# Will this change to a Trainium2 kernel pass its check?

The kernel runs 4 model parts in a row (lintf, samvit, mingru, tinystar) on the 8 cores of one Trainium2 chip. It is written with Tile and Bass and kept as a source tree under src/, which a build step joins into one file. The check builds it, runs it in the instruction-level simulator with the race detector on, and compares the outputs with a reference. The source before the change passes.

## The change

~~~diff
--- a/src/samvit/attend.py
+++ b/src/samvit/attend.py
@@ -47,7 +47,7 @@
     v = chain(p, vb.ap[:, 0:384], rows_by(t("s.hT"), t("s.wv"), slice(0, 384)) + [bias_row(p, t("s.rows"), C.ROW_V, slice(0, 384), 128)])
     v = p.dve.after(v).tensor_copy(t("s.v"), vb.ap[:, 0:384].rearrange("p (h f) -> p h f", h=6))
     vb.free = v
-    p.stream.through("s.up2", after=hT[0])
+    p.stream.through("s.down0", after=hT[0])
     return [q, k], v
 def stage(p, side):
     return project(p, norm(p, side))
--- a/src/samvit/mlp.py
+++ b/src/samvit/mlp.py
@@ -43,7 +43,7 @@
     x1 = projected(p, heads)
     spin(p, 4, 6)
     h2, xh = norm(p, x1)
-    p.stream.through("t.vec", after=h2[0])
+    p.stream.through("t.kn", after=h2[0])
     hid = up_gelu(p, t("s.hid"), t("s.h2T"), t("s.up"), t("s.cols"), C.BIAS_UP, (0, 1, 6, 7), h2, [p.stream.mark("s.up0", "s.up1", "s.up2")] * 3)
     for c, out in enumerate(halves(p, PARTIAL)):
         steps = [bias_row(p, t("s.half"), C.ROW_DOWN, C.COLS[c], 128)]
--- a/src/schedule.py
+++ b/src/schedule.py
@@ -68,7 +68,7 @@
             part = s_mlp.stage(p, heads)
             exchange.to_first(p, "y0", [(p.gathered["y0"], t("l.pair")[:, 1, :])], None)
             halves = exchange.scatter(p, "halves", t("s.halves"), t("s.part"), part, "R (m S j) c -> S (R m j) c", m=4, j=4)
-            p.stream.through("t.kn", after=halves.here)
+            p.stream.through("m.gate", after=halves.here)
         with p.section("mingru_tinystar"):
             p.act.engine.preload_act_table(FN.Silu)
             piece, y1 = m_windows.stage(p, None)
@@ -91,14 +91,14 @@
             h2 = t_mlp.project(p, mT)
             h2s = exchange.gather(p, "h2s", t("t.h2s"), t("t.h2T").rearrange("p k r -> p (k r)"), h2)
             warm.spin(p, 6, 10)
-            p.stream.hold(h2s.here)
+            part = t_mlp.stage(p, h2s)
+            shares = exchange.scatter(p, "shares", t("t.shares"), t("t.part"), part, "R p (S c) -> S p R c")
+            p.stream.hold(shares.here)
+            exchange.gather(p, "all", t("t.all"), t("t.y"), t_total.stage(p, shares))
         with tc.If(core == 0):
             outputs.by_rank(p, p.outs[0], p.gathered["y0"])
             outputs.by_fours(p, p.outs[1], p.gathered["y1"], 0, 16, 0)
             outputs.by_fours(p, p.outs[2], p.gathered["y2"], 7, 3, 0)
             outputs.by_fours(p, p.outs[2], p.gathered["y2"], 0, 7, 3)
-        with p.section("tinystar_mlp"):
-            shares = exchange.scatter(p, "shares", t("t.shares"), t("t.part"), t_mlp.stage(p, h2s), "R p (S c) -> S p R c")
-            exchange.gather(p, "all", t("t.all"), t("t.y"), t_total.stage(p, shares))
         nc.scalar.dma_start(out=p.outs[3], in_=t("t.all").rearrange("p s c -> p (s c)"))
 
~~~

## Review

The diff moves three stream.through cut points and, in src/schedule.py, replaces stream.hold(h2s.here) and moves the tinystar MLP out of its own section, ahead of the core 0 outputs. What does the whole schedule around those hunks look like: which sections, streams and outputs surround the moved statements?

~~~text
$ cat -n src/schedule.py | sed -n '20,99p'
20	from src.tinystar import attend as t_attend
21	from src.tinystar import keys as t_keys
22	from src.tinystar import loads as t_loads
23	from src.tinystar import mlp as t_mlp
24	from src.tinystar import plan as t_plan
25	from src.tinystar import query as t_query
26	from src.tinystar import total as t_total
27	PLAN = [*consts.PLAN, *slots.PLAN, *l_plan.PLAN, *s_plan.PLAN, *m_plan.PLAN, *t_plan.PLAN]
28	def fill(p, core):
29	    first, second = s_loads.batches(p, core)
30	    m_own, m_late = m_loads.batches(p)
31	    vec, kn, vn, t_first, t_late = t_loads.batches(p, core)
32	    for batches in (first, second, m_own[1:], m_own[:1], [vec, kn], m_late, t_first, [vn], t_late):
33	        p.stream.add(batches)
34	def ahead(p):
35	    ready = m_scan.ahead(p)
36	    t_query.ahead(p)
37	    p.dve.tensor_scalar(p.t("t.eighth"), p.t("t.rows")[0:2, :], 0.125, None, ALU.mult)
38	    return ready
39	def run(tc, ins, outs):
40	    with ExitStack() as stack, tc.manual_schedule():
41	        p = Program(tc, ins, outs, PLAN, stack)
42	        t, nc = p.t, p.nc
43	        p.stream.add(l_loads.batches(p))
44	        side = nc.vector.snap(nc.vector.partition_id() // 4)
45	        p.gathered = slots.gathered(p)
46	        with p.section("lintf"):
47	            p.stream.through("l.rows2")
48	            core = nc.sync.partition_id()
49	            fill(p, core)
50	            consts.make(p)
51	            nc.gpsimd.remote_dma_hostgen_rebase()
52	            k, mine = l_attend.stage(p)
53	            states = exchange.gather(p, "states", t("l.states"), t("l.mine").rearrange("p j f -> p (j f)"), mine)
54	            p.stream.through("s.rows", after=states.here)
55	            y = l_mlp.stage(p, l_mix.stage(p, k, states))
56	            warm.spin(p, 0, 10)
57	            rows = exchange.swap(p, "rows", t("l.pair")[:, 0, :], t("l.pair")[:, 1, :], y)
58	            p.stream.through("s.far", after=rows.here)
59	        with p.section("samvit"):
60	            s_attend.ahead(p)
61	            s_attend.prepare(p)
62	            qk, v = s_attend.stage(p, side)
63	            m_windows.prepare(p)
64	            mT = s_scores.stage(p, qk, v)
65	            heads = exchange.swap(p, "heads", t("s.other"), t("s.mT").rearrange("p j r -> p (j r)"), mT)
66	            p.stream.through("s.down1", after=heads.here)
67	            s_mlp.early(p, mT)
68	            part = s_mlp.stage(p, heads)
69	            exchange.to_first(p, "y0", [(p.gathered["y0"], t("l.pair")[:, 1, :])], None)
70	            halves = exchange.scatter(p, "halves", t("s.halves"), t("s.part"), part, "R (m S j) c -> S (R m j) c", m=4, j=4)
71	            p.stream.through("t.kn", after=halves.here)
72	        with p.section("mingru_tinystar"):
73	            p.act.engine.preload_act_table(FN.Silu)
74	            piece, y1 = m_windows.stage(p, None)
75	            pieces = exchange.gather(p, "pieces", t("m.pieces"), t("m.piece").rearrange("p k r -> p (k r)"), piece)
76	            p.stream.through("m.up", after=pieces.here)
77	            ready = ahead(p)
78	            t_keys.turn(p, range(0, 12), (4, 5, 6, 7), t_keys.double(p))
79	            warm.spin(p, 1, 4)
80	            g = m_scan.stage(p, pieces, ready)
81	            trail = exchange.scatter(p, "trail", t("m.gT"), t("m.g"), g)
82	            p.stream.through("m.down", after=trail.here)
83	            m_mlp.early(p)
84	            warm.spin(p, 1, 10)
85	            y2 = m_mlp.stage(p, trail)
86	            t_query.prepare(p)
87	            p.stream.through("t.vn")
88	            q, k, v = t_query.stage(p, y2)
89	            exchange.to_first(p, "y1y2", [(p.gathered["y1"], t("m.y1")), (p.gathered["y2"], t("m.y2"))], [y1, y2])
90	            mT = t_attend.stage(p, q, k, v)
91	            h2 = t_mlp.project(p, mT)
92	            h2s = exchange.gather(p, "h2s", t("t.h2s"), t("t.h2T").rearrange("p k r -> p (k r)"), h2)
93	            warm.spin(p, 6, 10)
94	            p.stream.hold(h2s.here)
95	        with tc.If(core == 0):
96	            outputs.by_rank(p, p.outs[0], p.gathered["y0"])
97	            outputs.by_fours(p, p.outs[1], p.gathered["y1"], 0, 16, 0)
98	            outputs.by_fours(p, p.outs[2], p.gathered["y2"], 7, 3, 0)
99	            outputs.by_fours(p, p.outs[2], p.gathered["y2"], 0, 7, 3)
~~~

The schedule showed the batches queued in src/schedule.py lines 32-33 and the through calls at 47-87, with hold at 94 just before the tc.If at 95. Where are through, hold, add and mark, and the exchange calls that the diff moves, defined?

~~~text
$ grep -rnE 'stream\.|def (through|hold|mark|add|section|gather|scatter|swap|to_first|by_rank|by_fours)\b' src
src/tinystar/query.py:11:    columns(p, t("t.cols"), parts, 3, p.stream.mark("t.vec"), p.act)
src/tinystar/query.py:14:    pool.after(p.stream.mark("t.vec")).tensor_copy(t("t.sel"), t("t.pick"))
src/tinystar/query.py:38:    p.doubled = p.dve.after(p.stream.mark("t.wk")).tensor_copy(t("t.wk")[:, :, 1, :], t("t.wk")[:, :, 0, :])
src/tinystar/query.py:39:    p.stream.through("t.down", after=hT)
src/tinystar/query.py:42:        q = chain(p, qb.ap[:, j * B : j * B + B], cols_by(t("t.hT"), t("t.wq"), slice(j * 128, j * 128 + 128)), [hT, p.stream.mark("t.wq")])
src/tinystar/query.py:65:    v = chain(p, vb.ap[:B, 0:64], steps, [hT, vb.free, p.stream.mark("t.wv")])
src/tinystar/query.py:81:    p.bank[bank].free = p.dve.after(m, p.stream.mark("t.vn")).tensor_copy(dst, src)
src/tinystar/mlp.py:12:    m = turned_product(p, p.bank[1], t("t.wo"), [(k, t("t.mT")[:, k, :]) for k in range(6)], B, 6, [mT, p.stream.mark("t.wo")], onto=True)
src/tinystar/mlp.py:28:    hid = up_gelu(p, t("t.hid"), x, t("t.up"), t("t.cols"), C.BIAS_UP, (0, 1, 2), h2s.there, [p.stream.mark("t.up")] * 3, per_bank=1)
src/tinystar/mlp.py:31:        steps = [(t("t.sel"), t("t.x1")[:, C.COLS[c]]), bias_row(p, t("t.eighth"), C.ROW_DOWN, C.COLS[c], C.TOTAL)] + [(t("t.hid")[:, j, :], t("t.down")[:, j, C.COLS[c]], hid[j], p.stream.mark("t.down")) for j in range(3)]
src/tinystar/attend.py:41:            lane = p.pe.after(m, p.stream.mark("t.vn"), v if j == 5 else None, p.bank[MIX].free)
src/samvit/mlp.py:23:        x1 = chain(p, out, [(other[:, k, :], t("s.far")[:, k, C.COLS[c]]) for k in range(3)], [heads.there, p.stream.mark("s.far")], part="next")
src/samvit/mlp.py:46:    p.stream.through("t.vec", after=h2[0])
src/samvit/mlp.py:47:    hid = up_gelu(p, t("s.hid"), t("s.h2T"), t("s.up"), t("s.cols"), C.BIAS_UP, (0, 1, 6, 7), h2, [p.stream.mark("s.up0", "s.up1", "s.up2")] * 3)
src/samvit/mlp.py:50:        steps += [(t("s.hid")[:, j, :], t("s.down")[:, j, C.COLS[c]], hid[j], p.stream.mark(f"s.down{j // 6}")) for j in range(12)]
src/samvit/attend.py:13:    columns(p, p.t("s.cols"), parts, 1, p.stream.mark("s.vec"), p.act)
src/samvit/attend.py:50:    p.stream.through("s.up2", after=hT[0])
src/schedule.py:33:        p.stream.add(batches)
src/schedule.py:43:        p.stream.add(l_loads.batches(p))
src/schedule.py:47:            p.stream.through("l.rows2")
src/schedule.py:54:            p.stream.through("s.rows", after=states.here)
src/schedule.py:58:            p.stream.through("s.far", after=rows.here)
src/schedule.py:66:            p.stream.through("s.down1", after=heads.here)
src/schedule.py:71:            p.stream.through("t.kn", after=halves.here)
src/schedule.py:76:            p.stream.through("m.up", after=pieces.here)
src/schedule.py:82:            p.stream.through("m.down", after=trail.here)
src/schedule.py:87:            p.stream.through("t.vn")
src/schedule.py:94:            p.stream.hold(h2s.here)
src/common/outputs.py:1:def by_rank(p, out, gathered):
src/common/outputs.py:3:def by_fours(p, out, gathered, first, count, at):
src/common/stream.py:17:    def add(self, batches):
src/common/stream.py:19:    def through(self, name, after=None):
src/common/stream.py:26:    def hold(self, mark):
src/common/stream.py:51:    def mark(self, *names):
src/common/exchange.py:29:def gather(p, name, every, mine, ready):
src/common/exchange.py:31:def scatter(p, name, out, mine, ready, pattern="R p S f -> S p R f", **sizes):
src/common/exchange.py:33:def swap(p, name, theirs, mine, ready):
src/common/exchange.py:42:def to_first(p, name, pieces, ready):
src/common/program.py:25:    def section(self, name):
src/common/program.py:33:            self.stream.begin()
(58 lines in all)
~~~

The grep showed add, through, hold and mark in src/common/stream.py lines 17-51, section in src/common/program.py line 25, and the exchange functions in src/common/exchange.py. What do through and hold do with a name already passed, with after, and with the mark of a batch that has not been issued?

~~~text
$ cat -n src/common/stream.py | sed -n '1,60p'
1	from src.common.isa import F32
2	from src.common.lanes import Mark
3	RING = 32
4	IN_FLIGHT = 4_000_000
5	LARGE = 60_000
6	class Batch:
7	    def __init__(self, name, loads, queue="sync"):
8	        self.name, self.loads, self.queue = name, loads, queue
9	class Stream:
10	    def __init__(self, program):
11	        self.nc = program.nc
12	        self.ring = [program.tc.alloc_semaphore(f"load{i}") for i in range(RING)]
13	        self.order, self.issued = [], 0
14	        self.begin()
15	    def begin(self):
16	        self.count, self.live, self.done, self.flying = [0] * RING, {}, [], []
17	    def add(self, batches):
18	        self.order += batches
19	    def through(self, name, after=None):
20	        self.hold(after)
21	        while True:
22	            batch = self.order.pop(0)
23	            self.issue(batch)
24	            if batch.name == name:
25	                return
26	    def hold(self, mark):
27	        if mark is not None:
28	            self.nc.sync.wait_ge(mark.sem, mark.count)
29	    def issue(self, batch):
30	        large = size_of(batch.loads[0][0]) >= LARGE
31	        groups = [[load] for load in batch.loads] if large else [batch.loads]
32	        self.live[batch.name] = [self.load(group, getattr(self.nc, batch.queue)) for group in groups]
33	    def load(self, loads, engine):
34	        slot = self.issued % RING
35	        self.issued += 1
36	        if self.count[slot]:
37	            engine.wait_ge(self.ring[slot], self.count[slot])
38	        self.count[slot] += 16 * len(loads)
39	        mark = Mark(self.ring[slot], self.count[slot])
40	        if engine is self.nc.sync:
41	            self.make_room(sum(size_of(dst) for dst, _ in loads), mark)
42	        for dst, src in loads:
43	            engine.dma_start(out=dst, in_=src).then_inc(self.ring[slot], 16)
44	        self.done += [(mark, dst) for dst, _ in loads]
45	        return mark
46	    def make_room(self, size, mark):
47	        while self.flying and sum(n for n, _ in self.flying) + size > IN_FLIGHT:
48	            _, oldest = self.flying.pop(0)
49	            self.nc.sync.wait_ge(oldest.sem, oldest.count)
50	        self.flying.append((size, mark))
51	    def mark(self, *names):
52	        return [self.live.get(n) for n in names]
53	    def finish(self, done):
54	        for mark, ap in self.done:
55	            t = ap.tensor
56	            done.setdefault((mark.sem, mark.count), []).append(t[tuple(slice(None) for _ in t.shape)])
57	def size_of(ap):
58	    n = 4 if ap.dtype == F32 else 2
59	    for k in ap.shape:
60	        n *= k
~~~

In src/common/stream.py, through pops and issues up to the name (lines 19-25), hold is a wait on sync (28), and mark uses live.get, so an unissued name gives None (52); begin clears live (16). What does section in src/common/program.py, named by the grep at line 25, do on entry and exit to counts and live?

~~~text
$ cat -n src/common/program.py | sed -n '1,75p'
1	from contextlib import contextmanager
2	from src.common.arena import Arena
3	from src.common.lanes import EPOCH, Lane
4	from src.common.stream import Stream
5	class Bank:
6	    def __init__(self, ap):
7	        self.ap, self.free = ap, None
8	class Program:
9	    def __init__(self, tc, ins, outs, plan, stack):
10	        self.tc, self.nc = tc, tc.nc
11	        nc = tc.nc
12	        self.ins = {k: v[tuple(slice(None) for _ in v.shape)] for k, v in ins.items()}
13	        self.outs = [v[:, :] for v in outs]
14	        engines = dict(pe=nc.tensor, act=nc.scalar, dve=nc.vector, pool=nc.gpsimd)
15	        self.lanes = {k: Lane(k, e, tc.alloc_semaphore("lane_" + k)) for k, e in engines.items()}
16	        self.pe, self.act, self.dve, self.pool = (self.lanes[k] for k in engines)
17	        self.arena = Arena(tc, plan, stack)
18	        self.pairs = self.arena.pairs
19	        self.bank = [Bank(self.pairs[i // 2][:, i % 2, :]) for i in range(8)]
20	        self.stream = Stream(self)
21	        self.entered = False
22	    def t(self, name):
23	        return self.arena.ap(name)
24	    @contextmanager
25	    def section(self, name):
26	        done = {}
27	        EPOCH[0] += 1
28	        with self.tc.tile_critical(name=name, done=done):
29	            for lane in self.lanes.values():
30	                lane.begin()
31	            for bank in self.bank:
32	                bank.free = None
33	            self.stream.begin()
34	            self.foreign = []
35	            yield
36	            self.stream.finish(done)
37	            for sem, count, ap in self.foreign:
38	                done.setdefault((sem, count), []).append(whole(ap))
39	            for lane in self.lanes.values():
40	                assert lane.covered, f"{name}: the last instructions of {lane.name} raise nothing"
41	                if lane.count:
42	                    done.setdefault((lane.sem, lane.count), []).extend(whole(a) for a in lane.touched.values())
43	def whole(ap):
44	    t = ap.tensor
45	    return t[tuple(slice(None) for _ in t.shape)]
~~~

In src/common/program.py, section enters a tile_critical, runs lane.begin, sets each bank.free to None and restarts stream (lines 28-33). Hazards: t_mlp.stage loses that boundary, so bank.free, load marks and shared bytes count; moved cuts could issue loads after their marks, overwrite live bytes or block sync. What do project and stage in src/tinystar/mlp.py wait on?

~~~text
$ cat -n src/tinystar/mlp.py | sed -n '1,45p'
1	from src.common.gelu import up_gelu
2	from src.common.isa import FN
3	from src.common.mm import bias_row, chain
4	from src.common.norm import centred_halves, statistics
5	from src.common.thin import add_rows, turned_product
6	from src.common.vectors import SIX
7	from src.tinystar import config as C
8	from src.tinystar.residual import B, PAIR, banks
9	from src.tinystar.query import affine, turned
10	def project(p, mT):
11	    t = p.t
12	    m = turned_product(p, p.bank[1], t("t.wo"), [(k, t("t.mT")[:, k, :]) for k in range(6)], B, 6, [mT, p.stream.mark("t.wo")], onto=True)
13	    m = p.dve.after(m).tensor_copy(t("t.yT"), p.bank[1].ap[:, 0 : 6 * B].rearrange("p (k r) -> p k r", k=6))
14	    low, high = banks(p, B)
15	    outs = [low[:, j * 128 : j * 128 + 128] for j in range(4)] + [high[:, j * 128 : j * 128 + 128] for j in range(2)]
16	    x1 = add_rows(p, outs, t("t.yT"), [m, p.bank[4].free, p.bank[5].free], fresh=(0, 4))
17	    row = p.pairs[PAIR][:B, :, :].rearrange("p a f -> p (a f)")[:, 0:768]
18	    root = statistics(p, row, C.COLS, t("stat"), t("mean"), t("root")[:, 0:1], C.EPS, x1)
19	    xn = centred_halves(p, t("t.xn"), p.pairs[PAIR][:B, :, :], t("mean"), t("root")[:, 0:1], t("root")[:, 1:2], root)
20	    m, src = turned(p, t("t.xn"), SIX, 2, xn)
21	    h2 = affine(p, t("t.h2T"), src, C.TILES_M, C.GAIN_M, C.BIAS_M, m)
22	    p.act.engine.preload_act_table(FN.Gelu_apprx_tanh)
23	    p.bank[4].free = p.bank[5].free = p.act.after(xn).copy(t("t.x1"), row)
24	    return h2
25	def stage(p, h2s):
26	    t = p.t
27	    x = t("t.h2s").rearrange("p s (k m j) -> p k m s j", k=6, j=4)
28	    hid = up_gelu(p, t("t.hid"), x, t("t.up"), t("t.cols"), C.BIAS_UP, (0, 1, 2), h2s.there, [p.stream.mark("t.up")] * 3, per_bank=1)
29	    marks = []
30	    for c, out in enumerate(banks(p, C.TOTAL)):
31	        steps = [(t("t.sel"), t("t.x1")[:, C.COLS[c]]), bias_row(p, t("t.eighth"), C.ROW_DOWN, C.COLS[c], C.TOTAL)] + [(t("t.hid")[:, j, :], t("t.down")[:, j, C.COLS[c]], hid[j], p.stream.mark("t.down")) for j in range(3)]
32	        m = chain(p, out, steps, p.bank[4 + c].free)
33	        marks.append(p.dve.after(m).tensor_copy(t("t.part")[:, C.COLS[c]], out) if c == 0 else p.act.after(m).copy(t("t.part")[:, C.COLS[c]], out))
34	    return marks
~~~

In src/tinystar/mlp.py, stage passes bank[4+c].free to the chain that reads t.x1, and project sets it to the act copy writing t.x1 (lines 23, 31-32); up_gelu is given h2s.there and the t.up mark (28). Lines 12-13 set no bank[1].free. How does exchange.py, named by the diff's scatter and gather, order senders, arrivals and here against there?

~~~text
$ cat -n src/common/exchange.py | sed -n '1,75p'
1	from concourse.libnrt import CoreAddress, get_dma_mask_from_physical, logical_to_physical_core_id
2	from concourse.replica_groups import get_cc_xor_peer_info
3	from src.common.isa import GROUP
4	from src.common.lanes import Mark
5	CORES_PER_NODE = 128
6	TO_FIRST = 4 * 16 + 4 * 8
7	class Sent:
8	    def __init__(self, here, there):
9	        self.here, self.there = here, there
10	def _semaphores(p, name):
11	    return [p.tc.alloc_semaphore(f"{name}_{end}", fresh=True) for end in ("in", "out")]
12	def _track(p, arrived, n, dst, sent, m, src):
13	    p.foreign += [(arrived, n, dst), (sent, m, src)]
14	    return Sent(Mark(sent, m), Mark(arrived, n))
15	def flat(marks):
16	    if isinstance(marks, (list, tuple)):
17	        return [m for part in marks for m in flat(part)]
18	    return [] if marks is None else [marks]
19	def _broadcast(p, name, dst, src, ready, **how):
20	    arrived, sent = _semaphores(p, name)
21	    pool, last = p.nc.gpsimd, flat(ready)
22	    p.pool.after(last[:-1])
23	    if not p.entered:
24	        how["bir_kernel_barrier"], p.entered = GROUP, True
25	    trigger = pool.remote_dma_broadcast_einops(dst, src, remote_sem=arrived, local_sem=sent, **how)
26	    if last:
27	        trigger.wait_op(last[-1].sem, last[-1].count, "sem-ge")
28	    return _track(p, arrived, trigger.ins.remote_sem_inc(), dst, sent, pool.remote_dma_broadcast_local_sem_inc, src)
29	def gather(p, name, every, mine, ready):
30	    return _broadcast(p, name, every, mine, ready, repeat="R p f -> S p R f")
31	def scatter(p, name, out, mine, ready, pattern="R p S f -> S p R f", **sizes):
32	    return _broadcast(p, name, out, mine, ready, rearrange=pattern, sizes=sizes or None)
33	def swap(p, name, theirs, mine, ready):
34	    arrived, sent = _semaphores(p, name)
35	    pool = p.nc.gpsimd
36	    for arm in pool.switch_core_id(n=CORES_PER_NODE):
37	        peer = get_cc_xor_peer_info(arm.logical, 4)
38	        pool.wait_ge(ready.sem, ready.count)
39	        pool.remote_dma(theirs, mine, remote_sem=arrived, local_sem=sent, pid=peer.peer_pid, routing_id=peer.peer_routing_id, dma_engine_mask=peer.peer_dma_mask)
40	    n = bin(peer.peer_dma_mask).count("1")
41	    return _track(p, arrived, n, theirs, sent, n, mine)
42	def to_first(p, name, pieces, ready):
43	    arrived, sent = _semaphores(p, name)
44	    pool = p.nc.gpsimd
45	    for arm in pool.switch_core_id(n=CORES_PER_NODE):
46	        rank = arm.logical % 8
47	        here, there = (logical_to_physical_core_id(k) for k in (arm.logical, arm.logical - rank))
48	        first, mask = CoreAddress.from_physical(there), get_dma_mask_from_physical(here, there)
49	        for m in flat(ready):
50	            pool.wait_ge(m.sem, m.count)
51	        for gathered, mine in pieces:
52	            pool.remote_dma(gathered[:, rank, :], mine, remote_sem=arrived, local_sem=sent, pid=first.pnc, routing_id=first.rid, dma_engine_mask=mask)
53	        own = len(pieces) * bin(mask).count("1")
54	        if rank:
55	            pool.nop().then_inc(arrived, len(pieces) * TO_FIRST)
56	        if own < len(pieces) * 16:
57	            pool.nop().then_inc(sent, len(pieces) * 16 - own)
58	    for gathered, mine in pieces:
59	        p.foreign += [(arrived, len(pieces) * TO_FIRST, gathered), (sent, len(pieces) * 16, mine)]
~~~

In exchange.py, broadcasts run on gpsimd with fresh in/out semaphores (lines 10-11, 21-27), and to_first leaves the count of its sends to the section end (58-59). Which shapes do the plans give t.kn and the other t. tiles?

~~~text
$ grep -rnE '^ *(\(?Tile|Slot|PLAN|\[?\(?"[lsmt]\.|.*(Reg|Slot|Tile)\("|.*\("(s\.(down|up|hid|half|part|halves|other|far|h2T|x1|mT|wq|wk|wv|hT)|t\.(kn|vec|vn|part|shares|hid|all|y|h2s|x1|cols)|m\.(gate|y1|y2|up|down))[0-9]?")' src
src/tinystar/query.py:11:    columns(p, t("t.cols"), parts, 3, p.stream.mark("t.vec"), p.act)
src/tinystar/query.py:14:    pool.after(p.stream.mark("t.vec")).tensor_copy(t("t.sel"), t("t.pick"))
src/tinystar/query.py:20:    four = p.t("t.cols")[:, tiles : tiles + 24].rearrange("p (k v) -> p k v", v=4)
src/tinystar/query.py:31:    t, cols = p.t, p.t("t.cols")
src/tinystar/query.py:32:    x = t("m.y2")[:B, :]
src/tinystar/query.py:80:    dst = p.t("t.vn")[64:65, seqs[0] : seqs[-1] + 1, 5, :]
src/tinystar/query.py:81:    p.bank[bank].free = p.dve.after(m, p.stream.mark("t.vn")).tensor_copy(dst, src)
src/tinystar/total.py:6:    m = chain(p, out, [(t("ident")[:n, :n], t("t.shares")[:, r, :]) for r in range(8)], [shares.there, bank.free])
src/tinystar/total.py:7:    return p.dve.after(m).tensor_copy(t("t.y"), out)
src/tinystar/mlp.py:23:    p.bank[4].free = p.bank[5].free = p.act.after(xn).copy(t("t.x1"), row)
src/tinystar/mlp.py:27:    x = t("t.h2s").rearrange("p s (k m j) -> p k m s j", k=6, j=4)
src/tinystar/mlp.py:28:    hid = up_gelu(p, t("t.hid"), x, t("t.up"), t("t.cols"), C.BIAS_UP, (0, 1, 2), h2s.there, [p.stream.mark("t.up")] * 3, per_bank=1)
src/tinystar/mlp.py:31:        steps = [(t("t.sel"), t("t.x1")[:, C.COLS[c]]), bias_row(p, t("t.eighth"), C.ROW_DOWN, C.COLS[c], C.TOTAL)] + [(t("t.hid")[:, j, :], t("t.down")[:, j, C.COLS[c]], hid[j], p.stream.mark("t.down")) for j in range(3)]
src/tinystar/mlp.py:33:        marks.append(p.dve.after(m).tensor_copy(t("t.part")[:, C.COLS[c]], out) if c == 0 else p.act.after(m).copy(t("t.part")[:, C.COLS[c]], out))
src/tinystar/plan.py:4:PLAN = [
src/tinystar/plan.py:6:        ("t.wide", (4, 768), BF16),
src/tinystar/plan.py:7:        ("t.cols", (128, 60), F32),
src/tinystar/plan.py:8:        ("t.tall", (6, 128), BF16),
src/tinystar/plan.py:9:        ("t.sel", (12, 96), BF16),
src/tinystar/plan.py:10:        ("t.swap", (128, 128), BF16),
src/tinystar/plan.py:13:        ("t.bias", (1, 384), BF16),
src/tinystar/plan.py:14:        ("t.rows", (4, 768), BF16),
src/tinystar/plan.py:15:        ("t.eighth", (2, 768), BF16),
src/tinystar/plan.py:16:        ("t.pick", (12, 96), F32),
src/tinystar/plan.py:19:        ("t.kn", (128, 12, 6, 64), BF16),
src/tinystar/plan.py:20:        ("t.vn", (128, 12, 6, 64), BF16),
src/tinystar/plan.py:21:        ("t.kT", (128, 12, 3, 128), BF16),
src/tinystar/plan.py:24:        ("t.wq", (128, 6, 768), BF16),
src/tinystar/plan.py:25:        ("t.wk", (128, 6, 2, 64), BF16),
src/tinystar/plan.py:26:        ("t.wv", (128, 6, 64), BF16),
src/tinystar/plan.py:29:        ("t.wo", (128, 6, 768), BF16),
src/tinystar/plan.py:30:        ("t.up", (128, 6, 384), BF16),
src/tinystar/plan.py:31:        ("t.down", (128, 3, 768), BF16),
src/tinystar/plan.py:34:        ("t.xn", (12, 768), BF16),
src/tinystar/plan.py:35:        ("t.hT", (128, 6, 12), BF16),
src/tinystar/plan.py:36:        ("t.hf", (128, 6, 12), F32),
src/tinystar/plan.py:37:        ("t.qT", (128, 6, 12), BF16),
src/tinystar/plan.py:38:        ("t.qq", (128, 12, 32), BF16),
src/tinystar/plan.py:39:        ("t.yT", (128, 6, 12), BF16),
src/tinystar/plan.py:40:        ("t.vnew", (12, 64), BF16),
(202 lines in all)
~~~

The grep listed the t. tiles in src/tinystar/plan.py up to t.vnew, with shapes but no offsets; placements of t.kn, m.gate, s.down, m.y1 and m.y2 were not shown. With what offset and lives do the plans place m.y1, and in what order do the Batch lists hold vec and kn?

~~~text
$ grep -rnE '^    [A-Za-z_]+\(.*\[ *$|Batch\("(s\.(up|down|far|rows|vec)|m\.(gate|up|down|in)|t\.|m\.)|"(s\.(up|down[01]?|half|halves|part|hid|h2T|other)|m\.(gate|y1|y2|pieces|piece))", \([0-9]|^def batches' src
src/tinystar/loads.py:22:def batches(p, core):
src/tinystar/loads.py:25:    plain = lambda name, src: Batch("t." + name, [(t("t." + name), i(src).rearrange("(k p) n -> p k n", p=128))])
src/tinystar/loads.py:29:        Batch("t.vec", wide_loads([i(n) for n in C.WIDE], t("t.wide")) + tall_loads([i(n) for n in C.TALL], t("t.tall")) + wide_loads([i("b_up")], t("t.bias")) + [
src/tinystar/loads.py:37:        Batch("t.kn", cache(p, core, "k", t("t.kn"))),
src/tinystar/loads.py:38:        Batch("t.vn", cache(p, core, "v", t("t.vn"))),
src/tinystar/loads.py:40:    first = [Batch("t.wq", split(t("t.wq"), "w_q")), Batch("t.wk", split(t("t.wk")[:, :, 0, :], "w_k")), Batch("t.wv", split(t("t.wv"), "w_v"))]
src/tinystar/loads.py:41:    return *own, first, [plain("wo", "w_o"), Batch("t.up", [(t("t.up"), tiled(i("w_up")))]), Batch("t.down", [(t("t.down"), tiled(i("w_down")))])]
src/samvit/plan.py:11:        ("s.half", (3, 768), BF16),
src/samvit/plan.py:19:        ("s.up", (128, 6, 1536), BF16),
src/samvit/plan.py:20:        ("s.down", (128, 12, 768), BF16),
src/samvit/plan.py:40:        ("s.h2T", (128, 6, 128), BF16),
src/samvit/plan.py:41:        ("s.hid", (128, 12, 128), BF16),
src/samvit/plan.py:42:        ("s.part", (128, 768), BF16),
src/samvit/loads.py:5:def batches(p, core):
src/samvit/loads.py:13:        Batch("s.vec", wide_loads([i(n) for n in C.WIDE], t("s.wide")) + tall_loads([i(n) for n in C.TALL], t("s.tall")) + wide_loads([i("b_up")], t("s.bias"))),
src/samvit/loads.py:14:        Batch("s.rows", wide_loads([i(n) for n in C.ROWS], t("s.rows"))),
src/samvit/loads.py:20:        Batch("s.far", [(t("s.far"), pick(1 - half))]),
src/common/slots.py:6:    ("s.other", (128, 384), BF16),
src/common/slots.py:7:    ("s.halves", (128, 768), BF16),
src/common/slots.py:8:    ("m.pieces", (128, 8, 192), BF16),
src/mingru/plan.py:21:        ("m.gate", (128, 4, 1536), BF16),
src/mingru/plan.py:25:    *pack("act", 0, (A, T), [("m.y1", (64, 768), BF16)]),
src/mingru/plan.py:30:        ("m.piece", (128, 4, 48), BF16),
src/mingru/plan.py:45:        ("m.y2", (40, 512), BF16),
src/mingru/loads.py:4:def batches(p):
src/mingru/loads.py:6:    plain = lambda name, src: Batch("m." + name, pieces(t("m." + name), i(src).rearrange("(k p) n -> p k n", p=128), 0, i(src).shape[0] // 128, 4))
src/mingru/loads.py:7:    split = lambda name, src: Batch("m." + name, pieces(t("m." + name), tiled(i(src)), 0, 4, 1))
src/mingru/loads.py:8:    w = lambda name, src: Batch("m." + name, [(t("m." + name), tiled(i(src)))])
src/mingru/loads.py:10:    small = Batch("m.vec", tall_loads([i("b_u"), i("b_f")], t("m.vec")) + [
src/lintf/loads.py:4:def batches(p):
~~~

The grep showed a pack call at src/mingru/plan.py line 25 with a region, an offset and a pair of lives for m.y1; it showed t.vec then t.kn Batch lines at src/tinystar/loads.py 29 and 37, but no Batch line for s.down0 or m.gate. Which region, offset and lives do the pack calls give?

~~~text
$ grep -rnE 'pack\(|^ *[A-Z](, [A-Z])+ = |"(s\.down|s\.up|m\.gate)[0-9{]|f"s\.(up|down)|return .*(gate|down0|own|late)|plain\("|w\("|split\("' src
src/tinystar/plan.py:5:    *pack("const", 4608, ("s_attend", S), [
src/tinystar/plan.py:12:    *pack("const", 15616, (FIRST, S), [
src/tinystar/plan.py:18:    *pack("w4", 0, (FIRST, A), [
src/tinystar/plan.py:23:    *pack("w1", 36864, ("s_attend", A), [
src/tinystar/plan.py:28:    *pack("w2", 20480, ("m_scan", S), [
src/tinystar/plan.py:33:    *pack("act", 2048, (A, S), [
src/tinystar/plan.py:50:    *pack("w2", 0, (A, S), [
src/tinystar/plan.py:54:    *pack("w2", 9216, (M, S), [
src/tinystar/loads.py:30:            (t("t.rows")[0:1, :], row("b_o")),
src/tinystar/loads.py:31:            (t("t.rows")[1:2, :], row("b_down")),
src/tinystar/loads.py:32:            (t("t.rows")[2:3, 0:64], row("b_k")),
src/tinystar/loads.py:33:            (t("t.rows")[2:3, 64:128], row("b_k")),
src/tinystar/loads.py:34:            (t("t.rows")[3:4, 0:64], row("b_v")),
src/tinystar/loads.py:41:    return *own, first, [plain("wo", "w_o"), Batch("t.up", [(t("t.up"), tiled(i("w_up")))]), Batch("t.down", [(t("t.down"), tiled(i("w_down")))])]
src/tinystar/attend.py:19:    return p.dve.after(m).tensor_reduce(p.t("t.top")[:, g : g + 1], p.pairs[1 + g][:, :, 0:384], XY, ALU.max, negate=True)
src/samvit/mlp.py:47:    hid = up_gelu(p, t("s.hid"), t("s.h2T"), t("s.up"), t("s.cols"), C.BIAS_UP, (0, 1, 6, 7), h2, [p.stream.mark("s.up0", "s.up1", "s.up2")] * 3)
src/samvit/mlp.py:50:        steps += [(t("s.hid")[:, j, :], t("s.down")[:, j, C.COLS[c]], hid[j], p.stream.mark(f"s.down{j // 6}")) for j in range(12)]
src/samvit/plan.py:5:    *pack("const", 7360, (FIRST, M), [
src/samvit/plan.py:13:    *pack("w2", 0, (FIRST, M), [
src/samvit/plan.py:23:    *pack("act", 0, (A, M), [
src/samvit/plan.py:28:    *pack("act", 4096, (A, M), [
src/samvit/plan.py:38:    *pack("act", 11392, (A, M), [
src/samvit/loads.py:16:        w("wq", "w_q"),
src/samvit/loads.py:17:        w("wk", "w_k"),
src/samvit/loads.py:18:        w("wv", "w_v"),
src/samvit/loads.py:21:        *[Batch(f"s.up{c}", pieces(t("s.up"), up, 2 * c, 2 * c + 2, 1)) for c in range(3)],
src/samvit/loads.py:24:        *[Batch(f"s.down{c}", pieces(t("s.down"), down, 6 * c, 6 * c + 6, 2)) for c in range(2)],
src/samvit/attend.py:50:    p.stream.through("s.up2", after=hT[0])
src/schedule.py:66:            p.stream.through("s.down1", after=heads.here)
src/common/slots.py:3:PLAN = pack("recv", 0, ("l_attend", "t_sum"), [
src/common/arena.py:18:def pack(region, start, span, items):
src/common/consts.py:4:PLAN = pack("const", 0, (FIRST, LAST), [
src/mingru/plan.py:5:    *pack("const", 1024, ("s_attend", M), [
src/mingru/plan.py:14:    *pack("w3", 0, (FIRST, M), [
src/mingru/plan.py:20:    *pack("w1", 0, ("s_attend", M), [
src/mingru/plan.py:25:    *pack("act", 0, (A, T), [("m.y1", (64, 768), BF16)]),
src/mingru/plan.py:26:    *pack("act", 2048, (A, M), [
src/mingru/plan.py:32:    *pack("act", 5120, (A, M), [
src/mingru/plan.py:40:    *pack("act", 12288, (A, T), [
src/mingru/loads.py:11:        (t("m.rows"), row("b_o")),
(59 lines in all)
~~~

The heads put t.kn in w4 at 0 and m.gate in w1 at 0 from "s_attend"; the printed samvit heads name const, w2 and act. The constants and the lintf heads were not shown. From src/tinystar/plan.py lines 33, 50 and 54: which tiles of the moved MLP lie there, how far do they reach, and what are A, M and S?

~~~text
$ cat -n src/tinystar/plan.py | sed -n '1,64p'
1	from src.common.arena import pack
2	from src.common.isa import BF16, F32
3	FIRST, A, M, S = "l_attend", "t_attend", "t_mlp", "t_sum"
4	PLAN = [
5	    *pack("const", 4608, ("s_attend", S), [
6	        ("t.wide", (4, 768), BF16),
7	        ("t.cols", (128, 60), F32),
8	        ("t.tall", (6, 128), BF16),
9	        ("t.sel", (12, 96), BF16),
10	        ("t.swap", (128, 128), BF16),
11	    ]),
12	    *pack("const", 15616, (FIRST, S), [
13	        ("t.bias", (1, 384), BF16),
14	        ("t.rows", (4, 768), BF16),
15	        ("t.eighth", (2, 768), BF16),
16	        ("t.pick", (12, 96), F32),
17	    ]),
18	    *pack("w4", 0, (FIRST, A), [
19	        ("t.kn", (128, 12, 6, 64), BF16),
20	        ("t.vn", (128, 12, 6, 64), BF16),
21	        ("t.kT", (128, 12, 3, 128), BF16),
22	    ]),
23	    *pack("w1", 36864, ("s_attend", A), [
24	        ("t.wq", (128, 6, 768), BF16),
25	        ("t.wk", (128, 6, 2, 64), BF16),
26	        ("t.wv", (128, 6, 64), BF16),
27	    ]),
28	    *pack("w2", 20480, ("m_scan", S), [
29	        ("t.wo", (128, 6, 768), BF16),
30	        ("t.up", (128, 6, 384), BF16),
31	        ("t.down", (128, 3, 768), BF16),
32	    ]),
33	    *pack("act", 2048, (A, S), [
34	        ("t.xn", (12, 768), BF16),
35	        ("t.hT", (128, 6, 12), BF16),
36	        ("t.hf", (128, 6, 12), F32),
37	        ("t.qT", (128, 6, 12), BF16),
38	        ("t.qq", (128, 12, 32), BF16),
39	        ("t.yT", (128, 6, 12), BF16),
40	        ("t.vnew", (12, 64), BF16),
41	        ("t.top", (128, 3), F32),
42	        ("t.tot", (128, 3, 2), F32),
43	        ("t.inv", (128, 3), F32),
44	        ("t.mix", (128, 3, 64), BF16),
45	        ("t.mT", (128, 6, 12), BF16),
46	        ("t.h2T", (128, 6, 12), BF16),
47	        ("t.x1", (12, 768), BF16),
48	        ("t.hid", (128, 3, 96), BF16),
49	    ]),
50	    *pack("w2", 0, (A, S), [
51	        ("t.pr", (128, 3, 2, 384), BF16),
52	        ("t.prT", (128, 3, 6, 128), BF16),
53	    ]),
54	    *pack("w2", 9216, (M, S), [
55	        ("t.part", (96, 768), BF16),
56	        ("t.y", (96, 96), BF16),
57	    ]),
58	]
~~~

In src/tinystar/plan.py, t.hid ends an act pack from 2048, t.part and t.y lie in w2 from 9216, after t.pr and t.prT at 0, and lives end at "t_sum". Open: where m.gate stands in its Batch order, who waits for its load, and when m.y1 and m.y2 end. How do src/mingru's lines set the last two of these?

~~~text
$ grep -rnE 'mark\(|stream|Batch\(|[ (\[](w|split|plain)\("|^ +return |^[A-Z][A-Z, ]* = |\*pack\(|m\.gate|"m\.y[12]"|^ +(own|late|m_)' src/mingru
src/mingru/windows.py:6:N = C.OWN
src/mingru/windows.py:18:    y = p.dve.after(a).tensor_copy(t("m.y1")[:, 0:512], low.ap[:N, :])
src/mingru/windows.py:23:    xn = p.dve.after(y, s).scalar_tensor_tensor(t("m.xn"), t("m.y1")[:, 0:512], root, t("m.ga"), ALU.mult, ALU.mult)
src/mingru/windows.py:24:    c = p.act.after(c).copy(t("m.y1")[:, 512:768], high.ap[:N, 0:256])
src/mingru/windows.py:29:    return piece, c
src/mingru/config.py:1:EPS = 1e-6
src/mingru/config.py:2:SHIFT = 1.5
src/mingru/config.py:3:WIDTH = 512
src/mingru/config.py:4:OWN, SENT = 64, 48
src/mingru/config.py:5:CRIT, REST = 12, 28
src/mingru/config.py:6:ROWS = CRIT + REST
src/mingru/config.py:7:LENGTH = 320
src/mingru/mlp.py:9:ALL = slice(0, 512)
src/mingru/mlp.py:10:RESIDUAL = 7
src/mingru/mlp.py:11:RING = ((1, 2), (3, 4), (5, 6))
src/mingru/mlp.py:13:    return p.bank[RESIDUAL].ap[: C.ROWS, :]
src/mingru/mlp.py:16:    chain(p, residual(p), [(t("m.order"), t("m.y1")[:, 0:512]), bias_row(p, t("m.rows"), 0, ALL, C.ROWS)], p.bank[RESIDUAL].free, part="first")
src/mingru/mlp.py:21:    return add_rows(p, outs, dst, m)
src/mingru/mlp.py:32:    p.stream.through("t.wv", after=h2)
src/mingru/mlp.py:35:        for b, w in ((gb, t("m.gate")), (ub, t("m.up"))):
src/mingru/mlp.py:38:                m = chain(p, p.bank[b].ap[:, n * rows : n * rows + rows], [(w[:, k, j * 128 : j * 128 + 128], t("m.h2T")[:, k, :]) for k in range(4)], [h2, p.stream.mark("m.gate", "m.up"), p.bank[b].free])
src/mingru/mlp.py:43:    steps = [(t("m.hid")[:, j, :], t("m.down")[:, j, :], hid[j // 4], p.stream.mark("m.down")) for j in range(12)]
src/mingru/mlp.py:45:    return p.dve.after(m).tensor_copy(t("m.y2"), residual(p))
src/mingru/plan.py:3:FIRST, A, G, M, T = "l_attend", "m_scan", "m_gates", "m_mlp", "t_attend"
src/mingru/plan.py:4:PLAN = [
src/mingru/plan.py:5:    *pack("const", 1024, ("s_attend", M), [
src/mingru/plan.py:14:    *pack("w3", 0, (FIRST, M), [
src/mingru/plan.py:20:    *pack("w1", 0, ("s_attend", M), [
src/mingru/plan.py:21:        ("m.gate", (128, 4, 1536), BF16),
src/mingru/plan.py:25:    *pack("act", 0, (A, T), [("m.y1", (64, 768), BF16)]),
src/mingru/plan.py:26:    *pack("act", 2048, (A, M), [
src/mingru/plan.py:32:    *pack("act", 5120, (A, M), [
src/mingru/plan.py:40:    *pack("act", 12288, (A, T), [
src/mingru/plan.py:45:        ("m.y2", (40, 512), BF16),
src/mingru/loads.py:1:from src.common.stream import Batch
src/mingru/loads.py:6:    plain = lambda name, src: Batch("m." + name, pieces(t("m." + name), i(src).rearrange("(k p) n -> p k n", p=128), 0, i(src).shape[0] // 128, 4))
src/mingru/loads.py:7:    split = lambda name, src: Batch("m." + name, pieces(t("m." + name), tiled(i(src)), 0, 4, 1))
src/mingru/loads.py:8:    w = lambda name, src: Batch("m." + name, [(t("m." + name), tiled(i(src)))])
src/mingru/loads.py:10:    small = Batch("m.vec", tall_loads([i("b_u"), i("b_f")], t("m.vec")) + [
src/mingru/loads.py:15:    own = [small, w("wf", "w_f"), w("wu", "w_u"), w("wy", "w_y"), plain("wo", "w_o")]
(45 lines in all)
~~~

In src/mingru, m.y1 and m.y2 lie in act at 0 and from 12288 until "t_attend", and mlp.py line 38 waits on mark("m.gate", "m.up"); the place of m.gate in its Batch order was not shown. What order follows src/mingru/loads.py line 15, and what bytes does slots.gathered, called at schedule line 45, give y0, y1 and y2?

~~~text
$ grep -rnE '^    \("[a-z]\.[A-Za-z0-9_]+", \(|gathered\(|^ +(return|y[012]|big|names).*(y0|y1|y2|gathered)|"y[012]"?:|("y[012]", \()|\(p\.t\(|"gate"|w_gate|return own|\.tile\(|bank = |def spin' src
src/tinystar/query.py:22:    m = p.dve.after(mark).tensor_tensor(p.t("t.hf"), src, column(gain), ALU.mult)
src/tinystar/total.py:4:    t, n, bank = p.t, C.TOTAL, p.bank[0]
src/tinystar/attend.py:19:    return p.dve.after(m).tensor_reduce(p.t("t.top")[:, g : g + 1], p.pairs[1 + g][:, :, 0:384], XY, ALU.max, negate=True)
src/tinystar/attend.py:27:    t, bank = p.t, p.bank[2 + 2 * g]
src/tinystar/attend.py:46:    t, bank = p.t, p.bank[0]
src/tinystar/attend.py:73:    d = p.dve.after(marks[-1]).tensor_reduce(p.t("t.inv"), p.t("t.tot"), X, ALU.add)
src/tinystar/attend.py:74:    return collected(p, m, p.dve.after(d).reciprocal(p.t("t.inv"), p.t("t.inv")))
src/tinystar/residual.py:9:    t, bank = p.t, p.bank[TURNED]
src/tinystar/keys.py:5:        bank = p.bank[banks[n % len(banks)]]
src/samvit/scores.py:7:    t, lo, bank = p.t, par * 64, p.bank[(EVEN, ODD)[par]]
src/samvit/scores.py:13:    t, bank = p.t, p.bank[(EVEN, ODD)[par]]
src/samvit/scores.py:28:    t, bank = p.t, p.bank[par]
src/samvit/attend.py:12:    parts = [(p.t("s.wide"), JOINED), (p.t("s.wide"), SIX), (p.t("s.tall"), [slice(0, 128)]), (p.t("s.bias"), hidden(12))]
src/schedule.py:37:    p.dve.tensor_scalar(p.t("t.eighth"), p.t("t.rows")[0:2, :], 0.125, None, ALU.mult)
src/schedule.py:45:        p.gathered = slots.gathered(p)
src/common/mm.py:13:    return (p.t("ident")[:n, i : i + 1].to_broadcast([n, rows]), stack[:n, cols])
src/common/slots.py:4:    ("l.states", (128, 8, 260), BF16),
src/common/slots.py:5:    ("l.pair", (128, 2, 512), BF16),
src/common/slots.py:6:    ("s.other", (128, 384), BF16),
src/common/slots.py:7:    ("s.halves", (128, 768), BF16),
src/common/slots.py:8:    ("m.pieces", (128, 8, 192), BF16),
src/common/slots.py:9:    ("m.gT", (128, 8, 40), BF16),
src/common/slots.py:10:    ("t.h2s", (128, 8, 72), BF16),
src/common/slots.py:11:    ("t.shares", (96, 8, 96), BF16),
src/common/slots.py:12:    ("t.all", (96, 8, 96), BF16),
src/common/slots.py:14:OUTPUTS = {"y0": (128, 8, 512), "y1": (64, 8, 768), "y2": (40, 8, 512)}
src/common/slots.py:15:def gathered(p):
src/common/slots.py:16:    return {n: p.nc.dram_tensor("gathered_" + n, list(s), BF16)[:, :, :] for n, s in OUTPUTS.items()}
src/common/warm.py:1:def spin(p, bank, count, after=None):
src/common/consts.py:16:    pool.memset(p.t("half"), -0.5)
src/common/gelu.py:10:        bank = p.bank[ring[(g // per_bank) % len(ring)]]
src/common/program.py:19:        self.bank = [Bank(self.pairs[i // 2][:, i % 2, :]) for i in range(8)]
src/mingru/mlp.py:45:    return p.dve.after(m).tensor_copy(t("m.y2"), residual(p))
src/mingru/loads.py:16:    return own, [split("gate", "w_mgate"), split("up", "w_mup"), plain("down", "w_mdown")]
src/lintf/mix.py:11:    t, bank = p.t, p.bank[5]
src/lintf/mix.py:24:    t, bank = p.t, p.bank[6]
src/lintf/mix.py:55:    return chain(p, p.bank[RESIDUAL].ap, rows_by(p.t("l.mT"), p.t("l.wo"), ALL), [mT, p.stream.mark("l.wo")], part="next")
src/lintf/mlp.py:11:    t, cols, bank = p.t, p.t("l.cols"), p.bank[RESIDUAL]
src/lintf/mlp.py:26:    t, bank = p.t, p.bank[RESIDUAL]
src/lintf/attend.py:38:    t, bank = p.t, p.bank[4]
~~~

The last lines gave the order m.gate, m.up, m.down (src/mingru/loads.py 16) and showed y0, y1, y2 gathered in DRAM tensors (src/common/slots.py 14-16), apart from t.shares and t.all in recv. Open: the internals of chain, up_gelu and Lane, the wait that covers t.sel, and full w1 and w4 tenancy. Do build and run confirm a pass?

## Verdict

1. The change issues s.down0, t.kn and m.gate earlier, joins the tinystar MLP to the mingru_tinystar section and puts the core 0 outputs after it.
2. Load order: src/schedule.py 32 puts vec and kn before m_late; src/mingru/loads.py 16 gives gate, up, down. Each through finds its name. s.down0 is issued before its mark; mark("m.gate") gives None (stream.py 52), and the finish of the samvit section (program.py 36) carries the load instead.
3. Bytes: t.kn holds w4 from "l_attend", m.gate w1 from "s_attend", s.down w2 from "l_attend". No samvit head printed uses w1 or w4. The lintf heads were not seen, but lintf is an earlier section.
4. Lost boundary: it reset bank.free and cleared the load marks (program.py 31-33, stream.py 16). Now up_gelu gets h2s.there and the t.up mark, chain gets the t.down mark, and bank[4] and bank[5].free are the act copy that writes t.x1 (tinystar/mlp.py 23-32). Bank 0 in total.py waits on shares.there.
5. m.y1 (act 0) and m.y2 (in the act pack from 12288) may still be in flight; t.hid ends a pack from 2048 and stays below 12288, and t.part lies in w2 from 9216, clear of both.
6. The core 0 outputs read DRAM tensors (slots.py 14-16); hold waits on sync for shares.here, and the t.up and t.down loads are issued before it, by through("t.down") (query.py 39).
7. The heaviest risk is t.sel, written by pool and read at mlp.py 31 without a mark. Likely h2s.there covers it; that stays open. The kernel likely passes.

Forecast: passes.

## The check

~~~text
tile_stack_lintf_samvit_mingru_tinystar.py: 46 modules, 1579 lines
Relative error of output 0 in the simulator: 2.730e-03
Relative error of output 1 in the simulator: 4.127e-03
Relative error of output 2 in the simulator: 5.169e-03
Relative error of output 3 in the simulator: 6.181e-03
1 passed
~~~

## What the pass rests on

The run passed with four relative errors from 2.730e-03 to 6.181e-03, so no hazard fired, though t.sel's cover was not shown. With the section boundary gone, bank[4].free and the t.up and t.down marks carry orders in src/tinystar/mlp.py lines 23-32. Does chain in src/common/mm.py, imported there at line 3, place its waits at the start or per step?

~~~text
$ cat -n src/common/mm.py | sed -n '1,60p'
1	def chain(p, out, steps, ready=None, part=None):
2	    for i, (a, b, *marks) in enumerate(steps):
3	        last = i == len(steps) - 1
4	        lane = p.pe.after(ready, marks)
5	        m = (lane if last else lane.quiet).matmul(out, a, b, start=part != "next" and i == 0, stop=last, skip_group_check=part is not None)
6	    return m
7	def rows_by(xT, w, cols):
8	    return [(xT[:, k, :], w[:, k, cols]) for k in range(xT.shape[1])]
9	def cols_by(xT, w, cols):
10	    return [(w[:, k, cols], xT[:, k, :]) for k in range(xT.shape[1])]
11	def bias_row(p, stack, i, cols, rows):
12	    n = i + 1
13	    return (p.t("ident")[:n, i : i + 1].to_broadcast([n, rows]), stack[:n, cols])
14	def bias_col(p, stack, i, cols, rows):
15	    n = i + 1
16	    return (stack[:n, cols], p.t("ident")[:n, i : i + 1].to_broadcast([n, rows]))
~~~

The result of the run showed a pass and nothing on lanes; src/common/mm.py showed the place of the waits in chain. In src/common/lanes.py, imported by src/common/program.py line 3, does after drop a wait on an engine's own mark, or one that an earlier wait covers, and what does EPOCH decide?

~~~text
$ cat -n src/common/lanes.py | sed -n '1,70p'
1	EPOCH = [0]
2	class Mark:
3	    def __init__(self, sem, count):
4	        self.sem, self.count, self.epoch = sem, count, EPOCH[0]
5	class Quiet:
6	    def __init__(self, lane):
7	        self.lane = lane
8	    def __getattr__(self, op):
9	        return lambda *args, **how: self.lane.issue(op, False, args, how)
10	class Lane:
11	    def __init__(self, name, engine, sem):
12	        self.name, self.engine, self.sem = name, engine, sem
13	        self.quiet = Quiet(self)
14	        self.begin()
15	    def begin(self):
16	        self.count, self.covered, self.seen, self.touched = 0, True, {}, {}
17	    def after(self, *marks):
18	        for m in marks:
19	            if isinstance(m, (list, tuple)):
20	                self.after(*m)
21	            elif m is not None and m.epoch == EPOCH[0] and self.seen.get(id(m.sem), 0) < m.count:
22	                self.engine.wait_ge(m.sem, m.count)
23	                self.seen[id(m.sem)] = m.count
24	        return self
25	    def issue(self, op, marked, args, how):
26	        for a in (*args, *how.values()):
27	            tensor = getattr(a, "tensor", None)
28	            if tensor is not None and tensor.name not in self.touched:
29	                self.touched[tensor.name] = a
30	        inst = getattr(self.engine, op)(*args, **how)
31	        self.covered = marked
32	        if not marked:
33	            return None
34	        inst.then_inc(self.sem, 1)
35	        self.count += 1
36	        return Mark(self.sem, self.count)
37	    def __getattr__(self, op):
38	        return lambda *args, **how: self.issue(op, True, args, how)
~~~

The stage in src/tinystar/mlp.py calls up_gelu at line 28 before the chains of lines 30-32. In src/common/gelu.py, on which marks does the tensor engine wait for each bank?

~~~text
$ cat -n src/common/gelu.py | sed -n '1,40p'
1	from src.common.isa import FN
2	from src.common.vectors import hidden
3	PER_BANK = 4
4	def up_gelu(p, hid, xT, w, cols, bias, ring, ready, landed, per_bank=PER_BANK, plain=False):
5	    tiles, rows, deep = hid.shape[1], hid.shape[2], xT.shape[1]
6	    units = [slice(j * 128, j * 128 + 128) for j in range(tiles)] if plain else hidden(tiles)
7	    column = lambda j: bias + (j if plain else 2 * j)
8	    marks = []
9	    for g in range(0, tiles, per_bank):
10	        bank = p.bank[ring[(g // per_bank) % len(ring)]]
11	        mine = range(g, min(g + per_bank, tiles))
12	        for j in mine:
13	            for k in range(deep):
14	                lane = p.pe.after(ready, landed[g // per_bank], bank.free)
15	                last = j == mine[-1] and k == deep - 1
16	                m = (lane if last else lane.quiet).matmul(bank.ap[:, (j - g) * rows : (j - g + 1) * rows], w[:, k, units[j]], xT[:, k, :], start=k == 0, stop=k == deep - 1)
17	        for j in mine:
18	            marks.append(p.act.after(m).activation(hid[:, j, :], bank.ap[:, (j - g) * rows : (j - g + 1) * rows], FN.Gelu_apprx_tanh, bias=cols[:, column(j) : column(j) + 1]))
19	        bank.free = marks[-1]
20	    return marks
~~~

chain waits per step (mm.py 4), and up_gelu passes ready to after before each matmul (gelu.py 14). In lanes.py line 21, after drops a mark of another epoch, so after dropped h2s.there at tinystar/mlp.py 28 in the old section, and it binds now. Whether that argument alone holds the joined MLP back until the gathered h2s has arrived is the question.

The joined MLP reads t.h2s, which the remote broadcast of all 8 cores fills. Before the change the section end stood between them, and Lane.after dropped h2s.there as a mark of an older epoch. Now the wait on h2s.there in up_gelu guards the read by the tensor engine; the hold is for sync alone. Without it the first up matmul follows the spin and the t.up load, and likely reads t.h2s before the gather fills it. The run should stop on a bad read of uninitialized bytes of t.h2s; if the bytes happen to be there, the race detector should name the pair.

~~~diff
--- a/src/tinystar/mlp.py
+++ b/src/tinystar/mlp.py
@@ -25,7 +25,7 @@
 def stage(p, h2s):
     t = p.t
     x = t("t.h2s").rearrange("p s (k m j) -> p k m s j", k=6, j=4)
-    hid = up_gelu(p, t("t.hid"), x, t("t.up"), t("t.cols"), C.BIAS_UP, (0, 1, 2), h2s.there, [p.stream.mark("t.up")] * 3, per_bank=1)
+    hid = up_gelu(p, t("t.hid"), x, t("t.up"), t("t.cols"), C.BIAS_UP, (0, 1, 2), None, [p.stream.mark("t.up")] * 3, per_bank=1)
     marks = []
     for c, out in enumerate(banks(p, C.TOTAL)):
         steps = [(t("t.sel"), t("t.x1")[:, C.COLS[c]]), bias_row(p, t("t.eighth"), C.ROW_DOWN, C.COLS[c], C.TOTAL)] + [(t("t.hid")[:, j, :], t("t.down")[:, j, C.COLS[c]], hid[j], p.stream.mark("t.down")) for j in range(3)]
~~~

The build should succeed and the run should fail: most likely a bad read of uninitialized t.h2s by a tensor engine matmul of up_gelu, less likely a RaceCondition between that read and the remote write.

~~~text
tile_stack_lintf_samvit_mingru_tinystar.py: 46 modules, 1579 lines
E   concourse.bass_interp.WorkerRaceCondition: Worker process crashed during simulation: 1 (exit code 1), 2 (exit code 1), 3 (exit code 1), 4 (exit code 1), 5 (exit code 1), 6 (exit code 1), 7 (exit code 1), 8 (exit code 1)
E   Worker 1 raised bass_rust.RaceCondition: Multi-core race on timed_kernel/t.h2s_4011: prior op issued by core 0, current op issued by core 0 (detected on core 0)
E   READ(timed_kernel/t.h2s_4011) without proper synchronization with prior op WRITE(timed_kernel/t.h2s_4011) that updates h2s_in to 2, but this READ only waited on h2s_in >= 0.
E   Prior Instruction I-4012 :  PL RemoteDMABroadcastHostgenTriggerAnt wait:S[lane_dve]>=118 out=[dt.bfloat16@timed_kernel/t.h2s_4011_set:[[576, 128], [1, 576]]] in=[dt.bfloat16@timed_kernel/t.h2T_4001_set:[[72, 128], [1, 72]]] contiguous_bytes=144 remote_sem=153 remote_sem_name=h2s_in local_sem_update=SyncUpdate(sync_type='semaphore', id=154, ant_name='h2s_out', update_mode='sem-add-imm', update_value=16, update_reg=None) src_stride_d=0 src_stride_i=262144 src_stride_j=0 dst_stride_s=144 dst_stride_i=262144 dst_stride_j=0 dim_i=128 dim_j=1 dst_shared=False cce=0 cce_dtype=0 replica_group_size=8 port_peer_only=False  layer=timed_kernel
E   Current Instruction I-4025 :  PE Matmult wait:S[load13]>=112 out=[dt.float32@pair0_set:[[1024, 128], [1, 96]]] in=[dt.bfloat16@timed_kernel/t.h2s_4011_set:[[576, 128], [4, 3], [72, 8], [1, 4]], dt.bfloat16@timed_kernel/t.up_162_set:[[2304, 128], [3, 128]]] start_tensor_calc=True stop_tensor_calc=False tile_size=(128, 128) tile_position=(0, 0)  layer=timed_kernel
E   Prior WRITE AP: PhysicalAccessPattern(ap=[[576, 128], [1, 72]], offset=0, dtype=dt.bfloat16, dynamic_ap_info=None, memref='timed_kernel/t.h2s_4011', memsetref='timed_kernel/t.h2s_4011_set', shape_register=None, bass_ap=None)
E   Current READ AP: PhysicalAccessPattern(ap=[[576, 128], [4, 3], [72, 8], [1, 4]], offset=0, dtype=dt.bfloat16, dynamic_ap_info=None, memref='timed_kernel/t.h2s_4011', memsetref='timed_kernel/t.h2s_4011_set', shape_register=None, bass_ap=None)
E   Shadow view of prior WRITE:1730
E   Shadow view of current READ:1733
E   Prior Instruction Traceback:
E     File "test_sim_stack_lintf_samvit_mingru_tinystar.py", line 1161, in test_tile_stack_lintf_samvit_mingru_tinystar
E       _rtest()
E     File "test_sim_stack_lintf_samvit_mingru_tinystar.py", line 867, in test_tile_stack_lintf_samvit_mingru_tinystar
E       _ret = tile_stack_lintf_samvit_mingru_tinystar_kernel(tc, ins, outs)
E     File "src/main.py:16, in tile_stack_lintf_samvit_mingru_tinystar_kernel
E       schedule__run(tc, ins, outs)
E     File "src/schedule.py:92, in schedule__run
E       h2s = common_exchange__gather(p, "h2s", t("t.h2s"), t("t.h2T").rearrange("p k r -> p (k r)"), h2)
E     File "src/common/exchange.py:30, in common_exchange__gather
E       return common_exchange___broadcast(p, name, every, mine, ready, repeat="R p f -> S p R f")
E     File "src/common/exchange.py:25, in common_exchange___broadcast
E       trigger = pool.remote_dma_broadcast_einops(dst, src, remote_sem=arrived, local_sem=sent, **how)
E     File "concourse/bass.py", line 830, in remote_dma_broadcast_einops
E   Current Instruction Traceback:
E     File "test_sim_stack_lintf_samvit_mingru_tinystar.py", line 1161, in test_tile_stack_lintf_samvit_mingru_tinystar
E       _rtest()
E     File "test_sim_stack_lintf_samvit_mingru_tinystar.py", line 867, in test_tile_stack_lintf_samvit_mingru_tinystar
E       _ret = tile_stack_lintf_samvit_mingru_tinystar_kernel(tc, ins, outs)
E     File "src/main.py:16, in tile_stack_lintf_samvit_mingru_tinystar_kernel
E       schedule__run(tc, ins, outs)
E     File "src/schedule.py:94, in schedule__run
E       part = tinystar_mlp__stage(p, h2s)
E     File "src/tinystar/mlp.py:28, in tinystar_mlp__stage
E       hid = common_gelu__up_gelu(p, t("t.hid"), x, t("t.up"), t("t.cols"), tinystar_config__BIAS_UP, (0, 1, 2), None, [p.stream.mark("t.up")] * 3, per_bank=1)
E     File "src/common/gelu.py:16, in common_gelu__up_gelu
E       m = (lane if last else lane.quiet).matmul(bank.ap[:, (j - g) * rows : (j - g + 1) * rows], w[:, k, units[j]], xT[:, k, :], start=k == 0, stop=k == deep - 1)
E     File "src/common/lanes.py:9, in <lambda>
E       return lambda *args, **how: self.lane.issue(op, False, args, how)
E     File "src/common/lanes.py:30, in issue
E       inst = getattr(self.engine, op)(*args, **how)
E   caused by RuntimeError: in instruction I-4025: OpDebugInfo(OpDebugInfoData { op_name: None, tensorizer_id: None, filename: Some("tile_stack_lintf_samvit_mingru_tinystar.py"), lineno: Some(94), bass_funcname: Some("common_lanes__Lane.issue"), kernel_name: Some("test_tile_stack_lintf_samvit_mingru_tinystar:timed_kernel"), 
E   (The other workers' errors are in this exception's `raised`, and on stderr.)
1 failed
~~~

## Why

The joined tinystar MLP reads t.h2s in the section whose gather fills it. In src/common/lanes.py line 21, Lane.after skips marks of another epoch; in the joined section h2s.there, passed to up_gelu at src/tinystar/mlp.py line 28, is of the current epoch and makes the tensor engine wait. With that argument set to None, worker 1 raised RaceCondition: the matmul's read of t.h2s had waited only on h2s_in >= 0, after a write that updates h2s_in to 2. The runs do not isolate the moved load cuts, the t.up and t.down marks, the bank[4] and bank[5] frees, or t.sel.

The try slipped in ranking a bad read of uninitialized bytes first; the printed error is the race detector's.

In these versions, the read of t.h2s held with a section end or the h2s.there wait between gather and matmul, and raced with neither.

Read before the verdict: src/schedule.py:20-99, src/common/stream.py:1-60, src/common/program.py:1-75, src/tinystar/mlp.py:1-45, src/common/exchange.py:1-75, src/tinystar/plan.py:1-64.
